# Will this change to a Trainium2 kernel pass its check?

The kernel runs 3 model parts in a row (ast, sdxl, stablelm) on the 8 cores of one Trainium2 chip. It is written with Tile and Bass and kept as a source tree under src/, which a build step joins into one file. The check builds it, runs it in the instruction-level simulator with the race detector on, and compares the outputs with a reference. The source before the change passes.

## The change

~~~diff
--- a/src/ast/attention.py
+++ b/src/ast/attention.py
@@ -19,7 +19,9 @@
     k.loaded(f"b_o{i}", nc.vector)
     m = k.dve.tick(nc.vector.tensor_tensor(p.xb[:, :WIDTH], p.x[:, :WIDTH], p.wide_of("b_o", i), op=ALU.add))
     tally, mark = p.got["mix"]
-    k.stream.window(13, (tally, mark))
+    k.stream.window(13, (tally, mark), *p.got["probe"])
+    for tt, mm in p.got["probe"]:
+        tt.wait(nc.tensor, mm)
     tally.wait(nc.tensor, mark)
     return project(k, p, f"ast{i}_o", p.mix_in, CHUNKS, PIECES, k.arena.banks[0:2], m)
 
--- a/src/common/attend.py
+++ b/src/common/attend.py
@@ -9,7 +9,7 @@
         ex.drain("k", "v")
         for tally in (k.act, k.dve):
             tally.wait(nc.gpsimd, tally.at)
-        ex.send("mix", mix_plan(heads, u, p.mixT, p.mix_in), distances=range(DIE))
+        ex.send("mix", mix_plan(heads, u, p.mixT, p.mix_in), distances=range(DIE), ends=(lambda d: f"mixl{d}") if u == heads.units - 1 else None)
         if u == heads.units - 1:
             n = ex.sent("past").at // 8
             ex.send("past", lambda me, to: [(k.ident[:32, 0:1], k.token[:, n : n + 1])], distances=(DIE,))
@@ -21,7 +21,10 @@
         before()
     k.warm(2, k.arena.banks[7])
     att.run(ready, p.got["k"], p.got["v"], after_unit, v_bias)
-    p.got["mix"] = ex.got("mix", DIE * heads.units)
+    p.got["mix"] = ex.got("mix", DIE * (heads.units - 1))
+    p.probe = p.got["probe"] = [ex.got(f"mixl{d}", 1) for d in range(DIE)]
+    for eng, d in ((nc.scalar, 1), (nc.vector, 2), (nc.gpsimd, 3)):
+        p.probe[d][0].wait(eng, p.probe[d][1])
     if gelu:
         nc.scalar.preload_act_table(ACTF.Gelu_apprx_tanh)
     k.warm(8, k.arena.banks[5])
--- a/src/sdxl/self_attention.py
+++ b/src/sdxl/self_attention.py
@@ -29,7 +29,9 @@
     k.dve.tick(nc.vector.tensor_tensor(p.xb[:, :WRAP], y0[:, :], bias[:, :WRAP], op=ALU.add))
     m = k.dve.tick(nc.vector.tensor_tensor(p.xb[:, WRAP:], y0[:, : WIDTH - WRAP], bias[:, WRAP:], op=ALU.add))
     tally, mark = p.got["mix"]
-    k.stream.window(52, (tally, mark))
+    k.stream.window(52, (tally, mark), *p.got["probe"])
+    for tt, mm in p.got["probe"]:
+        tt.wait(nc.tensor, mm)
     tally.wait(nc.tensor, mark)
     ex.sent("y0").wait(nc.vector, ex.sent("y0").at)
     return project(k, p, "sdxl_o", p.mix_in, CHUNKS, PIECES, k.arena.banks[0:4], m)
~~~

## Review

The diff splits the last unit's mix send into four tallies mixl0 to mixl3, made in src/common/attend.py. This look asks how attend.py orders the sends and the waits around that hunk.

~~~text
$ cat -n src/common/attend.py | sed -n '1,60p'
1	from src.common.dims import ACTF, ALU, AXIS, BF16, DIE, HEAD, P, SCALE, UNIT
2	from src.common.heads import by_chunk, mix_plan
3	from src.common.tally import Slot
4	def attend(k, p, heads, window, before=None, gelu=True, v_bias=None):
5	    ex, nc = k.exchange, k.nc
6	    att = Attention(k, heads, p)
7	    k.stream.window(window, p.got["v"])
8	    def after_unit(u):
9	        ex.drain("k", "v")
10	        for tally in (k.act, k.dve):
11	            tally.wait(nc.gpsimd, tally.at)
12	        ex.send("mix", mix_plan(heads, u, p.mixT, p.mix_in), distances=range(DIE))
13	        if u == heads.units - 1:
14	            n = ex.sent("past").at // 8
15	            ex.send("past", lambda me, to: [(k.ident[:32, 0:1], k.token[:, n : n + 1])], distances=(DIE,))
16	            p.got["past"] = ex.got("past", 1)
17	    ready = [(k.pool, p.ones), (k.act, k.act.at), (k.dve, k.dve.at)]
18	    for eng in (nc.scalar, nc.vector):
19	        ex.sent("mix").wait(eng, ex.sent("mix").at)
20	    if before:
21	        before()
22	    k.warm(2, k.arena.banks[7])
23	    att.run(ready, p.got["k"], p.got["v"], after_unit, v_bias)
24	    p.got["mix"] = ex.got("mix", DIE * heads.units)
25	    if gelu:
26	        nc.scalar.preload_act_table(ACTF.Gelu_apprx_tanh)
27	    k.warm(8, k.arena.banks[5])
28	class Attention:
29	    def __init__(self, k, heads, p):
30	        self.k, self.h = k, heads
31	        self.Q, self.K, self.V, self.mixT, self.PT, self.mixn = p.Q, p.K, p.V, p.mixT, p.PT, p.mixn
32	        b = k.arena.banks
33	        self.s_banks, self.t_banks, self.a_bank, self.r_bank = b[0:2], [b[2:4], b[4:6]], b[6], b[7]
34	        self.turn_bank = Slot(self.r_bank.ap[:HEAD])
35	        self.turn_bank.credits = list(self.r_bank.credits)
36	        self.nm2, self.nmb, self.recs = p.maxima
37	        self.row_marks, self.t_marks, self.norm_marks, self.scored = {}, {}, {}, 0
38	    def run(self, ready, far_k, far_v, after_unit, v_bias):
39	        nc = self.k.nc
40	        self.far_k, self.far_v, self.after_unit, self.v_bias = far_k, far_v, after_unit, v_bias
41	        for tally, mark in ready:
42	            tally.wait(nc.tensor, mark)
43	        last = self.last = self.h.units - 1
44	        steps = [(0, tb, half) for half in range(2) for tb in range(3)]
45	        steps += [(u, tb, half) for u in range(1, last + 1) for tb in range(3) for half in range(2)]
46	        def scores(n, warm=0):
47	            for s in steps[:n]:
48	                self.score(*s)
49	                self.k.warm(warm, self.a_bank, 2 * P)
50	            del steps[:n]
51	        scores(7, warm=1)
52	        self.row(0)
53	        scores(1)
54	        lag = None
55	        for u in range(last):
56	            for j in range(3):
57	                self.probs(u, j)
58	                scores(1)
59	                if j == 2 and u + 1 < last:
60	                    self.row(u + 1)
~~~

The diff passes an ends argument to ex.send and calls ex.got with new names. This look asks where send, got, sent and drain are defined and where the ends parameter is defined and used in src/.

~~~text
$ grep -rnE 'def (send|got|sent|drain|window|wait|tick)\b|ends=|probe|"mix"|mixT|mix_in' src
src/sdxl/self_attention.py:31:    tally, mark = p.got["mix"]
src/sdxl/self_attention.py:35:    return project(k, p, "sdxl_o", p.mix_in, CHUNKS, PIECES, k.arena.banks[0:4], m)
src/sdxl/mlp.py:15:        lands_on=("k", "v", "mix", "memory", "past"),
src/sdxl/mlp.py:65:    k.exchange.send("sums", lambda me, to: moves, distances=(slot,), ends=lambda d: f"sums{d}")
src/sdxl/plan.py:34:        self.Q, self.K, self.V, self.PT, self.mixn, self.mix_in = ast.Q, ast.K, ast.V, ast.PT, ast.mixn, ast.mix_in
src/sdxl/plan.py:36:        self.mixT = a.shared("mixT", [P, 3 * UNIT], BF16, tag="sdxl_mixT")
src/sdxl/memory.py:63:def send(k, p):
src/sdxl/cross_attention.py:104:    k.act.tick(nc.scalar.copy(p.mix_in[:, first : first + count, :], src))
src/sdxl/cross_attention.py:112:    k.exchange.sent("mix").wait(nc.vector, k.exchange.sent("mix").at)
src/sdxl/cross_attention.py:141:    return project(k, p, "sdxl_co", p.mix_in, CHUNKS, PIECES, k.arena.banks[0:4], xb_mark)
src/common/arena.py:13:    mix_in=(25216, 1920),
src/common/arena.py:40:    mixT=(24704, 2304),
src/common/arena.py:79:    lm_mixT=(44480, 1280),
src/common/stream.py:43:    def window(self, kilobytes, *after):
src/common/mlp.py:29:    ex.send(c.groups[-1][1], to_slot, distances=list(names), ends=lambda d: names[d])
src/common/tally.py:6:    def tick(self, ins, by=1):
src/common/tally.py:13:    def wait(self, eng, mark):
src/common/exchange.py:15:    def sent(self, name):
src/common/exchange.py:19:    def send(self, name, plan, distances=range(CORES), ends=None):
src/common/exchange.py:54:        self.send(name, lambda me, to: [(src, slot(me))], distances=(2, 4, 6, 1), ends=lambda d: f"{name}{d}")
src/common/exchange.py:71:    def got(self, name, senders):
src/common/exchange.py:73:    def drain(self, *names):
src/common/attend.py:12:        ex.send("mix", mix_plan(heads, u, p.mixT, p.mix_in), distances=range(DIE))
src/common/attend.py:19:        ex.sent("mix").wait(eng, ex.sent("mix").at)
src/common/attend.py:24:    p.got["mix"] = ex.got("mix", DIE * heads.units)
src/common/attend.py:31:        self.Q, self.K, self.V, self.mixT, self.PT, self.mixn = p.Q, p.K, p.V, p.mixT, p.PT, p.mixn
src/common/attend.py:227:        dst = self.mixT[rows, at : at + UNIT].rearrange("p (s c t) -> p s c t", s=DIE, c=3)[:, :, chunks]
src/common/qkv.py:36:def send(k, p, name, plan):
src/common/heads.py:23:def mix_plan(h, unit, mixT, mix_in):
src/common/heads.py:27:        return [(mixT[h.mix_rows(unit), at : at + OWN], mix_in[rows, head // 2, :])]
src/ast/plan.py:42:        self.mixT = a.shared("mixT", [P, 2 * UNIT], BF16, tag="ast_mixT")
src/ast/plan.py:43:        self.mix_in = a.kept("mix_in", [P, 10, OWN], BF16)
src/ast/attention.py:21:    tally, mark = p.got["mix"]
src/ast/attention.py:24:    return project(k, p, f"ast{i}_o", p.mix_in, CHUNKS, PIECES, k.arena.banks[0:2], m)
src/stablelm/output.py:7:    p.got["lm_mix", b] = k.exchange.spread(f"lm_mix{b}_", p.mixT[:, b, :], lambda r: p.mix_all[:, r, b, :], nc.scalar)
src/stablelm/plan.py:42:        self.mixT = a.shared("lm_mixT", [P, 2, POSITIONS], BF16)
src/stablelm/attention.py:75:    k.act.tick(nc.scalar.copy(p.mixT[:, b, :], out[:, :POSITIONS]))
~~~

The hunk at src/common/attend.py:12 loses the single mix end for the last unit, and the grep placed send, got, sent and drain in src/common/exchange.py. This look asks how ends changes the semaphore, the count and the sent tally, and what drain clears.

~~~text
$ cat -n src/common/exchange.py | sed -n '1,80p'
1	from concourse import bass
2	from src.common.chip import ARMS, ENGINES, FAR, NEAR, place_of, rank_of
3	from src.common.dims import CORES, DIE
4	from src.common.tally import Tally
5	PORTS = 32
6	class Exchange:
7	    def __init__(self, k):
8	        self.k, self.nc = k, k.nc
9	        self.arrivals, self.departures = {}, {}
10	        self.engines = {}
11	    def arrived(self, name):
12	        if name not in self.arrivals:
13	            self.arrivals[name] = Tally(self.k.tc, f"arrived_{name}")
14	        return self.arrivals[name]
15	    def sent(self, name):
16	        if name not in self.departures:
17	            self.departures[name] = Tally(self.k.tc, f"sent_{name}")
18	        return self.departures[name]
19	    def send(self, name, plan, distances=range(CORES), ends=None):
20	        ends = ends or (lambda d: name)
21	        near_only = all(d < DIE for d in distances)
22	        for d in distances:
23	            self.arrived(ends(d))
24	            self.engines[ends(d)] = 2 * ENGINES if near_only else ENGINES
25	        counts, idle = set(), []
26	        for arm in self.nc.gpsimd.switch_core_id(n=ARMS):
27	            me = rank_of(arm)
28	            transfers = []
29	            for mask, group in ((NEAR | FAR, range(0, 4)),) if near_only else ((NEAR, range(0, 4)), (FAR, range(4, 8))):
30	                pieces = []
31	                for d in distances:
32	                    if d not in group:
33	                        continue
34	                    moves = plan(me, me ^ d)
35	                    end = dict(write_sem=self.arrived(ends(d)).sem, **place_of(arm, me ^ d))
36	                    moves = [m for src, dst in moves for m in cut(src, dst)]
37	                    if mask == FAR:
38	                        moves = moves[len(moves) // 2 :] + moves[: len(moves) // 2]
39	                    pieces += [([src], [bass.Dst(dst, **end)]) for src, dst in moves]
40	                if pieces:
41	                    transfers.append(bass.RemoteDMATransfer(dma_engine_mask=mask, pieces=pieces))
42	            if transfers:
43	                self.nc.gpsimd.remote_dma_fused(transfers, local_sem=self.sent(name).sem)
44	                counts.add(ENGINES * (2 if near_only else len(transfers)))
45	            else:
46	                idle.append(rank_of(arm))
47	        assert len(counts) == 1, (name, counts)
48	        if idle:
49	            for arm in self.nc.gpsimd.switch_core_id(n=ARMS):
50	                if rank_of(arm) in idle:
51	                    self.nc.gpsimd.sem_inc(self.sent(name).sem, max(counts))
52	        self.sent(name).expect(counts.pop())
53	    def spread(self, name, src, slot, eng):
54	        self.send(name, lambda me, to: [(src, slot(me))], distances=(2, 4, 6, 1), ends=lambda d: f"{name}{d}")
55	        copy, tally = (eng.tensor_copy, self.k.dve) if eng is self.nc.vector else (eng.copy, self.k.act)
56	        for arm in eng.switch_core_id(n=ARMS):
57	            copy(slot(rank_of(arm)), src).then_inc(tally.sem, 1)
58	        marks = [(tally, tally.expect(1)), self.got(f"{name}1", 1)]
59	        for d in (2, 4, 6):
60	            tally, mark = self.got(f"{name}{d}", 1)
61	            marks.append((tally, mark))
62	            tally.wait(self.nc.gpsimd, mark)
63	            self.send(f"{name}_on", lambda me, to, d=d: [(slot(me ^ d), slot(me ^ d))], distances=(1,))
64	        return marks + [self.got(f"{name}_on", 3)]
65	    def reached(self, eng, marks, halfway):
66	        tally, mark = marks[2]
67	        tally.wait(eng, mark)
68	        halfway()
69	        for tally, mark in marks:
70	            tally.wait(eng, mark)
71	    def got(self, name, senders):
72	        return self.arrived(name), self.arrived(name).expect(self.engines[name] * senders)
73	    def drain(self, *names):
74	        for name, tally in self.departures.items():
75	            if not names or name in names:
76	                tally.wait(self.nc.gpsimd, tally.at)
77	def cut(src, dst):
78	    side = dst if "SB" in str(dst.space) else src
79	    first, n = side.start_partition(), side.shape[0]
80	    edges = [0] + [e for e in range(1, n) if (first + e) % PORTS == 0] + [n]
~~~

The earlier grep showed Tally.tick and Tally.wait in src/common/tally.py, which the new waits call on several engines. This look asks how wait compares and remembers marks, and how a got tally is counted.

~~~text
$ cat -n src/common/tally.py | sed -n '1,70p'
1	class Tally:
2	    def __init__(self, tc, name):
3	        self.sem = tc.alloc_semaphore(name)
4	        self.at = 0
5	        self.seen = {}
6	    def tick(self, ins, by=1):
7	        ins.then_inc(self.sem, by)
8	        self.at += by
9	        return self.at
10	    def expect(self, by):
11	        self.at += by
12	        return self.at
13	    def wait(self, eng, mark):
14	        if mark > self.seen.get(eng.engine, 0):
15	            eng.wait_ge(self.sem, mark)
16	            self.seen[eng.engine] = mark
17	class Slot:
18	    def __init__(self, ap):
19	        self.ap = ap
20	        self.credits = []
21	    def claim(self, eng):
22	        for tally, mark in self.credits:
23	            tally.wait(eng, mark)
24	        self.credits = []
25	    def give(self, tally, mark=None):
26	        self.credits.append((tally, tally.at if mark is None else mark))
~~~

The grep showed p.got["mix"] read in src/sdxl/self_attention.py and src/ast/attention.py, and the diff also stores p.probe and p.got["probe"]. This look asks who else iterates or indexes the got dictionary, or calls attend or project.

~~~text
$ grep -rnE '\.got\b|attend\(|project\(|residual|lands_on|\.marks\b' src
src/sdxl/self_attention.py:4:from src.common.residual import project
src/sdxl/self_attention.py:31:    tally, mark = p.got["mix"]
src/sdxl/self_attention.py:35:    return project(k, p, "sdxl_o", p.mix_in, CHUNKS, PIECES, k.arena.banks[0:4], m)
src/sdxl/layer.py:14:    attend(k, p, HEADS, window=39, before=lambda: memory.spread_values(k, p), gelu=False)
src/sdxl/layer.py:22:    k.exchange.got("y1", CORES)
src/sdxl/mlp.py:15:        lands_on=("k", "v", "mix", "memory", "past"),
src/sdxl/mlp.py:28:    tally, mark = p.got["past"]
src/sdxl/mlp.py:68:    got = {slot: ex.got(f"sums{slot}", 1) for slot in (3, 2, 1)}
src/sdxl/plan.py:27:        self.got = ast.got
src/sdxl/memory.py:66:    p.got["memory"] = k.exchange.got("memory", 8)
src/sdxl/memory.py:82:    tally, mark = p.got["memory"]
src/sdxl/cross_attention.py:4:from src.common.residual import project
src/sdxl/cross_attention.py:141:    return project(k, p, "sdxl_co", p.mix_in, CHUNKS, PIECES, k.arena.banks[0:4], xb_mark)
src/common/stream.py:15:        self.marks = []
src/common/stream.py:38:        for tally, mark in e.marks:
src/common/stream.py:73:        e.marks = self.steps[-AHEAD:]
src/common/mlp.py:4:    def __init__(self, chunks, eps, gain, shift, on_act, groups, lands_on=(), **layer_norm):
src/common/mlp.py:6:        self.groups, self.lands_on, self.layer_norm = groups, lands_on, layer_norm
src/common/mlp.py:24:    if c.lands_on:
src/common/mlp.py:25:        ex.drain(*c.lands_on)
src/common/mlp.py:32:            p.got[name] = ex.got(name, len([s for s in slots if s]))
src/common/mlp.py:45:            tally, mark = p.got[got]
src/common/exchange.py:58:        marks = [(tally, tally.expect(1)), self.got(f"{name}1", 1)]
src/common/exchange.py:60:            tally, mark = self.got(f"{name}{d}", 1)
src/common/exchange.py:64:        return marks + [self.got(f"{name}_on", 3)]
src/common/attend.py:4:def attend(k, p, heads, window, before=None, gelu=True, v_bias=None):
src/common/attend.py:7:    k.stream.window(window, p.got["v"])
src/common/attend.py:16:            p.got["past"] = ex.got("past", 1)
src/common/attend.py:23:    att.run(ready, p.got["k"], p.got["v"], after_unit, v_bias)
src/common/attend.py:24:    p.got["mix"] = ex.got("mix", DIE * heads.units)
src/common/qkv.py:14:            tally, mark = p.got[got]
src/common/qkv.py:21:            if "past" in p.got:
src/common/qkv.py:22:                tally, mark = p.got["past"]
src/common/qkv.py:40:    p.got[name] = k.exchange.got(name, 1)
src/common/residual.py:3:def project(k, p, layer, lhs, chunks, pieces, banks, xb_mark, first=0):
src/ast/layer.py:26:        attend(k, p, HEADS, window=(31, 31)[i], v_bias=v_bias)
src/ast/layer.py:39:    k.exchange.got("y0", CORES)
src/ast/mlp.py:41:    p.got["sum"] = ex.got("sum", 1)
src/ast/mlp.py:51:    tally, mark = p.got["sum"]
src/ast/plan.py:53:        self.got = {}
(60 lines in all)
~~~

The exchange lines showed per-end arrival tallies, still one sent tally, and drain using departures, while Tally.wait skips marks already seen per engine. The diff's hunks in src/ast/attention.py and src/sdxl/self_attention.py end in project, which the grep placed in src/common/residual.py. This look asks how it orders its matmuls, banks and remaining engine work.

~~~text
$ cat -n src/common/residual.py | sed -n '1,45p'
1	from src.common.dims import ALU, OWN
2	from src.common.proj import tokens_major
3	def project(k, p, layer, lhs, chunks, pieces, banks, xb_mark, first=0):
4	    nc, out = k.nc, []
5	    for n, ((entry, col, at, cols), bank) in enumerate(zip(pieces, banks)):
6	        w = k.stream.use(f"{layer}{entry}")
7	        bank.claim(nc.tensor)
8	        m = k.pe.tick(tokens_major(k, bank.ap[:OWN, :cols], lhs, w, chunks, col, cols))
9	        if n + 1 == len(pieces) or pieces[n + 1][0] != entry:
10	            k.stream.release(f"{layer}{entry}", m)
11	        k.pe.wait(nc.vector, m)
12	        out.append(add(k, p.x, p.xb, bank, at, cols, xb_mark))
13	    p.x_mark = k.dve.at
14	    return out
15	def add(k, x, xb, bank, at, cols, xb_mark):
16	    k.dve.wait(k.nc.vector, xb_mark)
17	    part = slice(at, at + cols)
18	    m = k.dve.tick(k.nc.vector.tensor_tensor(x[:, part], bank.ap[:OWN, :cols], xb[:, part], op=ALU.add))
19	    bank.give(k.dve)
20	    return (at, at + cols, k.dve, m)
~~~

Both hunks pass more marks to k.stream.window, and the grep placed window at src/common/stream.py:43. This look asks on which engine those marks are waited for, and whether weight loads behind them can block.

~~~text
$ cat -n src/common/stream.py | sed -n '1,80p'
1	from src.common.arena import RING
2	from src.common.dims import P
3	from src.common.tally import Tally
4	STEP = 3200
5	AHEAD = 4
6	class Entry:
7	    def __init__(self, name, chunks, *sources):
8	        self.name, self.chunks, self.sources, cols = name, chunks, [], 0
9	        for src in sources:
10	            self.sources.append((cols, src.shape[-1], src))
11	            cols += src.shape[-1]
12	        self.cols = cols
13	        self.bytes = 2 * chunks * cols
14	        self.offset = self.ap = None
15	        self.marks = []
16	        self.freed = None
17	class Side:
18	    def __init__(self, name, emit, size):
19	        self.name, self.emit, self.bytes = name, emit, size
20	class Stream:
21	    def __init__(self, k):
22	        self.k, self.nc, self.eng = k, k.nc, k.nc.sync
23	        self.sems = [Tally(k.tc, f"load{i}") for i in range(2 * AHEAD)]
24	        self.queue, self.resident, self.by_name, self.late = [], [], {}, []
25	        self.head = 0
26	        self.steps = []
27	        self.ahead = 3
28	    def add(self, items):
29	        self.queue += items
30	        for e in items:
31	            assert e.name not in self.by_name, e.name
32	            self.by_name[e.name] = e
33	    def use(self, name, eng=None):
34	        e = self.by_name[name]
35	        while e.ap is None:
36	            self.late.append(self.queue[0].name)
37	            assert self._next(), f"{name}: the ring is too small for this order"
38	        for tally, mark in e.marks:
39	            tally.wait(eng or self.nc.tensor, mark)
40	        return e.ap
41	    def release(self, name, mark=None):
42	        self.by_name[name].freed = self.k.pe.at if mark is None else mark
43	    def window(self, kilobytes, *after):
44	        left = 1024 * kilobytes
45	        while self.queue and self.queue[0].bytes <= left:
46	            size = self.queue[0].bytes
47	            for tally, mark in after:
48	                tally.wait(self.eng, mark)
49	            if not self._next():
50	                return
51	            left -= size
52	    def _next(self):
53	        e = self.queue[0]
54	        if isinstance(e, Side):
55	            self.queue.pop(0)
56	            e.emit()
57	            return True
58	        at = self.head if self.head + e.bytes <= RING else 0
59	        over = [r for r in self.resident if r.offset < at + e.bytes and r.offset + r.bytes > at]
60	        if any(r.freed is None for r in over):
61	            return False
62	        self.queue.pop(0)
63	        for r in over:
64	            self.k.pe.wait(self.eng, r.freed)
65	        self.resident = [r for r in self.resident if r not in over] + [e]
66	        e.offset = at
67	        flat = self.k.arena.ring[:, at // 2 : at // 2 + e.bytes // 2]
68	        e.ap = flat.rearrange("p (c m) -> p c m", c=e.chunks)
69	        step = max(1, STEP // (2 * e.cols))
70	        for c in range(0, e.chunks, step):
71	            part = slice(c, min(c + step, e.chunks))
72	            self._step([(e.ap[:, part, at : at + n], src[:, part]) for at, n, src in e.sources])
73	        e.marks = self.steps[-AHEAD:]
74	        self.head = at + e.bytes
75	        return True
76	    def _step(self, moves):
77	        if len(self.steps) >= self.ahead:
78	            tally, mark = self.steps[-self.ahead]
79	            tally.wait(self.eng, mark)
80	        tally = self.sems[len(self.steps) % len(self.sems)]
~~~

The diff's mix_plan lies in src/common/heads.py by the grep, and hunk src/common/attend.py:12 uses distances 0 to DIE-1. This look asks which mix_in parts each unit and sender writes.

~~~text
$ cat -n src/common/heads.py | sed -n '1,50p'
1	from src.common.dims import DIE, HEAD, OWN, P, UNIT
2	V_COLS = HEAD + 2
3	QUARTER = P // DIE
4	class Heads:
5	    def __init__(self, units):
6	        self.units = units
7	    def head(self, rank, unit):
8	        return self.units * (rank % DIE) + unit
9	    def mix_col(self, unit):
10	        return UNIT * (unit // 2)
11	    def mix_rows(self, unit):
12	        return slice(HEAD, P) if unit % 2 else slice(0, HEAD)
13	def by_chunk(ap, first=0, slots=DIE):
14	    return ap.rearrange("p (c s t) -> p s c t", s=DIE, t=QUARTER)[:, first : first + slots]
15	def far_plan(units, K=None, V=None):
16	    def plan(me, to):
17	        if K is not None:
18	            flat = lambda half: K[0:HEAD, half, 0:units, :].rearrange("p u t -> p (u t)")
19	        else:
20	            flat = lambda half: V[:, half, 0:units, :, :].rearrange("p u c e -> p (u c e)")
21	        return [(flat(0), flat(1))]
22	    return plan
23	def mix_plan(h, unit, mixT, mix_in):
24	    def plan(me, to):
25	        head, at = h.head(me, unit), h.mix_col(unit) + OWN * (me ^ to)
26	        rows = slice(head % 2 * HEAD, head % 2 * HEAD + HEAD)
27	        return [(mixT[h.mix_rows(unit), at : at + OWN], mix_in[rows, head // 2, :])]
28	    return plan
29	def token_runs(rank, first=0, count=OWN, at=None):
30	    start = OWN * rank + first if at is None else at
31	    out, done = [], 0
32	    while done < count:
33	        chunk, p = divmod(start + done, P)
34	        n = min(count - done, P - p)
35	        out.append((first + done, n, chunk, p))
36	        done += n
37	    return out
~~~

The grep showed src/sdxl/self_attention.py:31 as one reader of the mix mark and its neighbours are in the diff. This look asks what else that file does before and after the wait, and on which engine.

~~~text
$ cat -n src/sdxl/self_attention.py | sed -n '1,40p'
1	from src.common.dims import ALU
2	from src.common.mlp import Norm, share
3	from src.common.qkv import GROUPS, Split, kqv
4	from src.common.residual import project
5	from src.sdxl.config import CHUNKS, EPS, HEADS, PIECES, WIDTH
6	WRAP = 768
7	def qkv(k, p, y0, pieces):
8	    cols = p.cols
9	    norm = Norm(
10	        CHUNKS,
11	        EPS,
12	        lambda c: cols.get("g_a", c),
13	        lambda c: cols.get("b_a", c),
14	        on_act=3,
15	        groups=GROUPS,
16	        targets=lambda b: [b, b + 6] if b < 4 else [b],
17	    )
18	    pieces = pieces + [(0, WIDTH - WRAP, *pieces[-1][2:])]
19	    share(k, p, norm, y0, pieces, lambda: k.warm(10, k.arena.banks[5]), buffer=p.hTq, blocks=WRAP // 128)
20	    k.warm(5, k.arena.banks[5])
21	    for tally, mark in p.h_ready:
22	        tally.wait(k.nc.tensor, mark)
23	    kqv(k, p, Split("sdxl", HEADS, CHUNKS))
24	def out(k, p, y0):
25	    nc, ex = k.nc, k.exchange
26	    bias = p.wide_of("b_o")
27	    k.loaded("sdxl_b_o", nc.vector)
28	    k.dve.wait(nc.vector, p.x_mark)
29	    k.dve.tick(nc.vector.tensor_tensor(p.xb[:, :WRAP], y0[:, :], bias[:, :WRAP], op=ALU.add))
30	    m = k.dve.tick(nc.vector.tensor_tensor(p.xb[:, WRAP:], y0[:, : WIDTH - WRAP], bias[:, WRAP:], op=ALU.add))
31	    tally, mark = p.got["mix"]
32	    k.stream.window(52, (tally, mark))
33	    tally.wait(nc.tensor, mark)
34	    ex.sent("y0").wait(nc.vector, ex.sent("y0").at)
35	    return project(k, p, "sdxl_o", p.mix_in, CHUNKS, PIECES, k.arena.banks[0:4], m)
~~~

The lines showed project reading mix_in through nc.tensor, window waiting on nc.sync, and mix_plan giving one move per sender. Open hazards: several write semaphores in one fused transfer, semaphore supply, reuse of mixl in a later layer, and blocked engines. This look asks what lib/concourse says on write_sem and semaphore limits.

~~~text
$ grep -rnE 'write_sem|def alloc_semaphore|[Oo]ut of semaphores|[Nn]o free semaphore|NUM_SEM|MAX_REMOTE|local_sem' lib/concourse
(library or docs, not printed)
~~~

The diff adds blocking waits on scalar, vector and gpsimd after att.run, whose tail is in src/common/attend.py from the first look. This look asks how run ends for the last unit.

~~~text
$ cat -n src/common/attend.py | sed -n '55,125p'
55	        for u in range(last):
56	            for j in range(3):
57	                self.probs(u, j)
58	                scores(1)
59	                if j == 2 and u + 1 < last:
60	                    self.row(u + 1)
61	                if u + 1 == last and j > 0:
62	                    self.row(last, j - 1)
63	                if lag is not None:
64	                    self.values(*lag)
65	                lag = (u, j)
66	                if j == 2 and u > 0:
67	                    self.turn(u - 1)
68	                scores(1)
69	        self.row(last, 2)
70	        self.block_probs(0)
71	        self.values(*lag)
72	        self.block_probs(1)
73	        self.block_values(0)
74	        self.turn(last - 1)
75	        self.block_probs(2)
76	        self.block_values(1)
77	        self.block_turn((0, 1), self.turn_bank, False)
78	        self.block_values(2)
79	        self.block_turn((2,), self.t_banks[0][0], True)
80	        self.r_bank.credits += self.turn_bank.credits
81	    def score(self, u, tb, half):
82	        k, nc = self.k, self.k.nc
83	        q0, bank = u * UNIT, self.s_banks[self.scored % 2]
84	        self.scored += 1
85	        if half == 1:
86	            self.far_k[0].wait(nc.tensor, self.far_k[1])
87	        bank.claim(nc.tensor)
88	        q = self.Q[:, q0 + tb * P : q0 + (tb + 1) * P]
89	        m = k.pe.tick(nc.tensor.matmul(bank.ap[:, :UNIT], lhsT=q, rhs=self.K[:, half, u, :], start=True, stop=True))
90	        k.pe.wait(nc.vector, m)
91	        k.dve.tick(nc.vector.tensor_reduce(self.nm2[:, u % 2, tb, half : half + 1], bank.ap[:, :UNIT], axis=AXIS.X, op=ALU.max, negate=True))
92	        bank.give(k.dve)
93	        blocks = slice(tb, tb + 1) if u == self.last else slice(0, 3)
94	        if half == 1 and (tb == 2 or u == self.last):
95	            k.dve.wait(nc.vector, k.dve.at)
96	            if u >= 2:
97	                k.pe.wait(nc.vector, self.row_marks[u - 2][0])
98	            nm = self.nm2[:, u % 2, blocks]
99	            k.dve.tick(nc.vector.tensor_tensor(self.nmb[:, u % 2, blocks], nm[:, :, 0], nm[:, :, 1], op=ALU.min))
100	            self.row_marks[u, tb] = self.row_marks[u] = [None, k.dve.at]
101	    def row(self, u, block=None):
102	        k, nc = self.k, self.k.nc
103	        marks = self.row_marks[u] if block is None else self.row_marks[u, block]
104	        k.dve.wait(nc.tensor, marks[1])
105	        self.r_bank.claim(nc.tensor)
106	        out = self.r_bank.ap[HEAD : HEAD + 1]
107	        blocks = range(3) if block is None else (block,)
108	        for tb in blocks:
109	            ins = nc.tensor.matmul(out[:, tb * P : (tb + 1) * P], lhsT=self.nmb[:, u % 2, tb : tb + 1], rhs=k.ident[:], start=True, stop=True)
110	        m = marks[0] = k.pe.tick(ins)
111	        k.pe.wait(nc.scalar, m)
112	        a, z = blocks[0] * P, (blocks[-1] + 1) * P
113	        marks[1] = k.act.tick(nc.scalar.copy(self.Q[HEAD : HEAD + 1, u * UNIT + a : u * UNIT + z], out[:, a:z]))
114	        self.r_bank.give(k.act)
115	    def probs(self, u, j):
116	        k, nc = self.k, self.k.nc
117	        q0 = u * UNIT
118	        if j == 0:
119	            k.act.wait(nc.tensor, self.row_marks[u][1])
120	        pair = self.t_banks[(3 * u + j) % 2]
121	        for i, bank in enumerate(pair):
122	            bank.claim(nc.tensor)
123	            ins = nc.tensor.matmul(bank.ap[:, :UNIT], lhsT=self.keys(u, 2 * j + i), rhs=self.Q[:, q0 : q0 + UNIT], start=True, stop=True)
124	        src, pt = self.exp_source(3 * u + j, ins), self.PT[u % 2]
125	        if j == 0:
~~~

The grep listed src/ast/layer.py:26 calling attend in a loop, so mixl tallies are reused by a later layer. This look asks what lies between two attend calls.

~~~text
$ cat -n src/ast/layer.py | sed -n '1,50p'
1	from src.ast.attention import out, qkv
2	from src.ast.config import HEADS, LAYERS, WIDTH
3	from src.ast.mlp import mlp
4	from src.common.attend import attend
5	from src.common.consts import clear_qk, zero_row
6	from src.common.dims import CORES, HEAD, OWN
7	from src.sdxl import memory
8	def run(k, p, warm, more_loads, stages, sdxl):
9	    nc = k.nc
10	    loaded = k.loaded("x", nc.vector)
11	    pieces = [(0, 384, *loaded), (384, WIDTH, *loaded)]
12	    k.warm(8, k.arena.banks[5])
13	    p.early.turn(k.arena.banks[0])
14	    def first_steps():
15	        p.cols.turn(k.arena.banks[6])
16	        clear_qk(k, p.Q, p.K, p.V)
17	        p.x_mark = k.dve.tick(nc.vector.tensor_copy(p.x[:, :WIDTH], p.x_in[:]))
18	    for i in range(LAYERS):
19	        x = p.x_in if i == 0 else p.x
20	        p.ones = zero_row(k, p.Q) if i else 0
21	        if i == 0:
22	            qkv(k, p, i, x, pieces, warm, first_steps)
23	        else:
24	            qkv(k, p, i, x, pieces, lambda: (memory.turn(k, sdxl), k.warm(5, k.arena.banks[5])))
25	        v_bias = lambda u, i=i: p.cols.by_layer("b_v", i, u)[:HEAD]
26	        attend(k, p, HEADS, window=(31, 31)[i], v_bias=v_bias)
27	        pieces = out(k, p, i)
28	        if i == 1:
29	            sdxl.load_wide(k, ("b_o",))
30	        if i == 0:
31	            pieces = mlp(k, p, i, pieces, False, warm, between={12: more_loads})
32	        else:
33	            between = {4 * (n + 1): stage for n, stage in enumerate(stages)}
34	            pieces = mlp(k, p, i, pieces, True, lambda: memory.keys_values(k, sdxl), lambda: memory.send(k, sdxl), between)
35	    return pieces
36	def gather(k, p, y0_all):
37	    k.dve.wait(k.nc.gpsimd, p.x_mark)
38	    k.exchange.send("y0", lambda me, to: [(p.y0[:, :], y0_all[me * OWN : (me + 1) * OWN, :])] if to == 0 else [])
39	    k.exchange.got("y0", CORES)
~~~

src/common/attend.py:69-79 ends run with the last unit's blocks, and src/ast/layer.py:18-34 puts out and mlp between attends. Semaphore supply and the cross-layer order of peers remain open. Does the changed kernel pass the check?

## Verdict

1. The change moves the last unit's mix arrivals from semaphore mix to mixl0 to mixl3, one per distance, and lets scalar, vector and gpsimd each wait for one.
2. Read of mix_in: one mark for DIE * units sends guarded it. Now tensor waits for mix at DIE * (units - 1) and for all four probes before project (src/common/residual.py:3-8). Exchange.got and send use the same engine factor, lines 24 and 72, so the two parts cover each arrival.
3. Several ends in one send: src/common/exchange.py:31-39 sets write_sem per destination, and spread, line 54, already sends with several ends. The local count stays in sent("mix"), so drain and the mixT wait at attend.py:18-19 are unchanged.
4. Weight ring: window (stream.py:43-51) waits on nc.sync for the added marks. The ring's own waits, lines 59-64, are untouched.
5. Deadlock: the new waits stand after att.run, so after the core's own last send if after_unit is called within run, which is likely but was not read. Peers then need nothing behind these waits for the mix sends these waits count.
6. Reuse of mixl by a later layer: out and mlp lie between the attends (ast/layer.py:26-34). Their exchanges likely order a peer's next send after the waits, but this stays open.
7. Semaphore supply: four more are allocated and the limit was not read, so this stays open. It weighs most for a refusal, but four is likely affordable. The kernel likely passes.

Forecast: passes.

## The check

~~~text
tile_stack_ast_sdxl_stablelm.py: 38 modules, 2234 lines
Relative error of output 0 in the simulator: 3.940e-03
Relative error of output 1 in the simulator: 4.774e-03
Relative error of output 2 in the simulator: 4.948e-03
1 passed
~~~

## What the pass rests on

The check passed, so neither semaphore supply nor reuse of mixl stopped the kernel. The diff puts a tensor wait on the four probes ahead of project in src/ast/attention.py. This look asks for the exact lines there and what else stands between attend and project on tensor.

~~~text
$ cat -n src/ast/attention.py | sed -n '1,30p'
1	from src.ast.config import CHUNKS, EPS, HEADS, PIECES, WIDTH
2	from src.common.dims import ALU
3	from src.common.mlp import Norm, share
4	from src.common.qkv import GROUPS, Split, kqv
5	from src.common.residual import project
6	def qkv(k, p, i, x, pieces, filler, after_share=None):
7	    cols = p.cols
8	    g, b = (lambda c, key=key: p.early.get((key, i), c) for key in ("g_a", "b_a"))
9	    share(k, p, Norm(CHUNKS, EPS, g, b, on_act=2, groups=GROUPS), x, pieces, filler, buffer=p.hTq)
10	    if after_share:
11	        after_share()
12	    k.warm(5, k.arena.banks[5])
13	    for tally, mark in p.h_ready:
14	        tally.wait(k.nc.tensor, mark)
15	    kqv(k, p, Split(f"ast{i}", HEADS, CHUNKS, bias=lambda b: cols.by_layer("b_kq", i, b)))
16	def out(k, p, i):
17	    nc = k.nc
18	    k.dve.wait(nc.vector, p.x_mark)
19	    k.loaded(f"b_o{i}", nc.vector)
20	    m = k.dve.tick(nc.vector.tensor_tensor(p.xb[:, :WIDTH], p.x[:, :WIDTH], p.wide_of("b_o", i), op=ALU.add))
21	    tally, mark = p.got["mix"]
22	    k.stream.window(13, (tally, mark), *p.got["probe"])
23	    for tt, mm in p.got["probe"]:
24	        tt.wait(nc.tensor, mm)
25	    tally.wait(nc.tensor, mark)
26	    return project(k, p, f"ast{i}_o", p.mix_in, CHUNKS, PIECES, k.arena.banks[0:2], m)
~~~

src/common/stream.py:47-48 waits on nc.sync and use at line 38 makes tensor wait for load marks, which could replace the probe wait. This look asks in which order the _o weights are queued against the window calls of attend and out.

~~~text
$ grep -rnE 'stream\.(window|add|use)\(|Entry\(|_o\b|_o\{|def warm' src
src/main.py:29:        "stablelm_w_o": (None, ALL),
src/sdxl/self_attention.py:26:    bias = p.wide_of("b_o")
src/sdxl/self_attention.py:27:    k.loaded("sdxl_b_o", nc.vector)
src/sdxl/self_attention.py:32:    k.stream.window(52, (tally, mark), *p.got["probe"])
src/sdxl/self_attention.py:37:    return project(k, p, "sdxl_o", p.mix_in, CHUNKS, PIECES, k.arena.banks[0:4], m)
src/sdxl/mlp.py:35:    k.stream.window(9, (k.pe, k.pe.at))
src/sdxl/mlp.py:46:                w = k.stream.use(f"sdxl_down{m // 5}")
src/sdxl/mlp.py:71:    k.stream.window(9, *got.values())
src/sdxl/plan.py:8:WIDE_KEYS = ("b_o", "b_co", "b_down")
src/sdxl/plan.py:11:    return [Entry(f"sdxl_{key}{i}", CHUNKS, rows(w, 0, CHUNKS, 640 * i, 640)) for i in range(2)]
src/sdxl/plan.py:13:    return [Entry(f"sdxl_{key}", MEM_CHUNKS, rows(k.ins[f"sdxl_w_{key}"], 0, MEM_CHUNKS)) for key in ("ck", "cv")]
src/sdxl/plan.py:16:    out = [Entry("sdxl_kq", CHUNKS, *k_q_v[:2]), Entry("sdxl_v", CHUNKS, k_q_v[2])]
src/sdxl/plan.py:21:            out.append(Entry(f"sdxl_{key}{i}", CHUNKS, rows(k.ins[f"sdxl_w_{key}"], 0, CHUNKS, 640 * i, 640)))
src/sdxl/plan.py:22:    out += [Entry(f"sdxl_down{i}", 5, rows(k.ins["sdxl_w_down"], 5 * i, 5)) for i in range(2)]
src/sdxl/memory.py:37:    w = k.stream.use("sdxl_ck")
src/sdxl/memory.py:53:    w = k.stream.use("sdxl_cv")
src/sdxl/cross_attention.py:18:        w = k.stream.use(f"sdxl_cq{half}")
src/sdxl/cross_attention.py:111:    k.stream.window(52)
src/sdxl/cross_attention.py:114:    def warm(n):
src/schedule.py:26:        k.stream.add(stream_order(k, a, s, q))
src/schedule.py:27:        k.stream.window(9)
src/schedule.py:35:        def warm():
src/common/core.py:23:    def warm(self, n, bank, cols=512):
src/common/mlp.py:48:            k.stream.window(c.windows[got], (tally, mark))
src/common/mlp.py:58:                w = k.stream.use(entry)
src/common/attend.py:7:    k.stream.window(window, p.got["v"])
src/common/qkv.py:42:    w = k.stream.use(f"{s.layer}_kq")
src/common/qkv.py:69:    w = k.stream.use(f"{s.layer}_v")
src/common/residual.py:6:        w = k.stream.use(f"{layer}{entry}")
src/ast/layer.py:29:            sdxl.load_wide(k, ("b_o",))
src/ast/mlp.py:27:        w = k.stream.use(f"ast{i}_down{m // CHUNKS}")
src/ast/mlp.py:52:    k.stream.window(8, (tally, mark))
src/ast/plan.py:10:WIDE_KEYS = ("b_o", "b_down")
src/ast/plan.py:25:        out.append(Entry(f"ast{i}_kq", CHUNKS, rows(of("k"), 0, CHUNKS), rows(of("q"), 0, CHUNKS)))
src/ast/plan.py:26:        out += [Entry(f"ast{i}_{key}", CHUNKS, rows(of(key), 0, CHUNKS)) for key in ("v", "o")]
src/ast/plan.py:27:        out += [Entry(f"ast{i}_up{j}", CHUNKS, rows(of("up"), 0, CHUNKS, WIDTH * j, WIDTH)) for j in range(2)]
src/ast/plan.py:28:        out += [Entry(f"ast{i}_down{j}", CHUNKS, rows(of("down"), CHUNKS * j, CHUNKS)) for j in range(2)]
src/ast/attention.py:19:    k.loaded(f"b_o{i}", nc.vector)
src/ast/attention.py:20:    m = k.dve.tick(nc.vector.tensor_tensor(p.xb[:, :WIDTH], p.x[:, :WIDTH], p.wide_of("b_o", i), op=ALU.add))
src/ast/attention.py:22:    k.stream.window(13, (tally, mark), *p.got["probe"])
(48 lines in all)
~~~

The lines showed that src/ast/plan.py:26 lists the entry for ast o right after v, so its load likely precedes window(13) in src/ast/attention.py. With the loop at src/ast/attention.py:23-24 removed, does anything else order the last unit's arrivals before the matmuls?

The tensor waits for mixl0 to mixl3 at src/ast/attention.py:23-24 guard the matmuls of project, which read mix_in. The remaining mix mark covers DIE * (units - 1) arrivals and leaves out the last unit. Scalar, vector, gpsimd and sync still wait for probes, but the ast o weights likely load before those sync waits and tensor then has no path through them. The last unit's remote writes and the matmul reads should be unordered, a data race on mix_in.

~~~diff
--- a/src/ast/attention.py
+++ b/src/ast/attention.py
@@ -20,8 +20,6 @@
     m = k.dve.tick(nc.vector.tensor_tensor(p.xb[:, :WIDTH], p.x[:, :WIDTH], p.wide_of("b_o", i), op=ALU.add))
     tally, mark = p.got["mix"]
     k.stream.window(13, (tally, mark), *p.got["probe"])
-    for tt, mm in p.got["probe"]:
-        tt.wait(nc.tensor, mm)
     tally.wait(nc.tensor, mark)
     return project(k, p, f"ast{i}_o", p.mix_in, CHUNKS, PIECES, k.arena.banks[0:2], m)
 
~~~

The kernel should build, and the race detector should report a data race in the ast output projection between a remote write into mix_in and a tensor matmul read. An unwritten or conflicting read of mix_in is the less likely first message.

~~~text
tile_stack_ast_sdxl_stablelm.py: 38 modules, 2232 lines
E   concourse.bass_interp.WorkerFailure: Worker process crashed during simulation: 2 (exit code 1), 4 (exit code 1), 6 (exit code 1), 7 (exit code 1), 8 (exit code 1)
E   Worker 2 raised RuntimeError: Attempt to read data for sbuf tensor timed_kernel/mix_in_112 (id: 25) accessed memory that's partially uninitialized [len(self.mem_ids) = 99]
E   caused by RuntimeError: in instruction I-2642: OpDebugInfo(OpDebugInfoData { op_name: None, tensorizer_id: None, filename: Some("tile_stack_ast_sdxl_stablelm.py"), lineno: Some(801), bass_funcname: Some("common_proj__tokens_major"), kernel_name: Some("test_tile_stack_ast_sdxl_stablelm:timed_kernel"), 
E   (The other workers' errors are in this exception's `raised`, and on stderr.)
1 failed
~~~

## Why

The changed kernel passes. In src/common/attend.py the last unit's arrivals in mix_in move from semaphore mix to mixl0 to mixl3, and the mix mark now covers DIE * (units - 1) sends. In src/ast/attention.py, tensor waits for these four marks as well as mix before project reads mix_in. With that probe loop removed, worker 2 failed in tokens_major: its read found mix_in partially uninitialized. The probe waits in attend.py and the window marks stayed. The try removed four tensor waits together and left sdxl untouched, so it isolates neither one wait nor the sdxl loop.

The try's forecast named a data race, but the uninitialized-read check spoke.

In these runs, ast's projection held with tensor waiting for every unit's arrivals in mix_in, and the kernel failed without its waits for the last unit's.

Read before the verdict: src/common/attend.py:1-60, src/common/exchange.py:1-80, src/common/tally.py:1-70, src/common/residual.py:1-45, src/common/stream.py:1-80, src/common/heads.py:1-50, src/sdxl/self_attention.py:1-40, src/common/attend.py:55-125, src/ast/layer.py:1-50.
